# Will this change to a Trainium2 kernel pass its check?

The kernel runs 3 model parts in a row (gte, moonl, ernie) on the 8 cores of one Trainium2 chip. It is written with Tile and Bass and kept as a source tree under src/, which a build step joins into one file. The check builds it, runs it in the instruction-level simulator with the race detector on, and compares the outputs with a reference. The source before the change passes.

## The change

~~~diff
--- a/src/moonl/loads.py
+++ b/src/moonl/loads.py
@@ -12,7 +12,7 @@
     return out
 def out_w(k):
     wo = k.ins["moonl_w_o"][:, :].rearrange("(h r x) d -> h x r d", h=2, r=8)
-    return [x for pair in zip(*(pieces("mwo", k.m.mwo[64 * h : 64 * h + 64], wo[h], 2) for h in range(2))) for x in pair]
+    return [x for pair in zip(*(pieces("mwo", k.m.mwo[64 * h : 64 * h + 64], wo[h], 4) for h in range(2))) for x in pair]
 def gate_w(k):
     return pieces("mwg", k.m.mwg[:], by_row(k, "moonl_w_gate"), 1)
 def up_w(k):
--- a/src/schedule.py
+++ b/src/schedule.py
@@ -30,17 +30,16 @@
 def loads(k):
     s, gate = k.s, stream.gate
     gwu, gwd = g_loads.up_w(k), g_loads.down_w(k)
-    mwg, mwu, mwd = m_loads.gate_w(k), m_loads.up_w(k), m_loads.down_w(k)
-    items = g_loads.own(k) + m_loads.queries(k) + gwu[:4]
-    items += [gate(s.s_mix, SENT)] + gwu[4:] + m_loads.latent(k) + gwd[:4]
-    items += [gate(s.s_x1, SENT)] + gwd[4:] + m_loads.out_w(k) + mwd[:2]
-    items += [gate(s.up, 4)] + mwg[:2]
-    items += [gate(s.s_part, SENT)] + mwg[2:] + mwu[:3]
-    items += [gate(s.s_lat, 4 * SENT)] + mwu[3:] + mwd[2:]
-    items += [gate(s.s_mmix, SENT)] + e_loads.keys(k)
-    items += [gate(s.s_h2, SENT)] + e_loads.values(k) + e_loads.proj(k)
-    items += [gate(s.up, 7)] + e_loads.out_w(k)
-    items += [gate(s.s_mpart, SENT), gate(s.s_y, SENT)] + e_loads.mlp_w(k)
+    mwd, kc, ewo = m_loads.down_w(k), e_loads.keys(k), e_loads.out_w(k)
+    items = g_loads.own(k) + m_loads.queries(k) + gwu[:2]
+    items += [gate(s.s_mix, SENT)] + gwu[2:] + gwd[:3]
+    items += [gate(s.s_x1, SENT)] + gwd[3:] + m_loads.latent(k) + m_loads.out_w(k)
+    items += [gate(s.s_part, SENT), gate(s.up, 4)] + m_loads.gate_w(k)
+    items += [gate(s.s_lat, 4 * SENT)] + m_loads.up_w(k) + mwd[:2]
+    items += [gate(s.s_mmix, SENT)] + mwd[2:] + kc[:3]
+    items += [gate(s.s_h2, SENT)] + kc[3:] + e_loads.proj(k)
+    items += [gate(s.up, 7)] + ewo[:2]
+    items += [gate(s.s_mpart, SENT), gate(s.s_y, SENT)] + e_loads.values(k) + ewo[2:] + e_loads.mlp_w(k)
     return items
 def sp(k):
     nc, s = k.nc, k.s
~~~

## Review

The diff reorders the weight loads in loads(k) of src/schedule.py and splits the out_w pieces of src/moonl/loads.py by 4 instead of 2. The first question, from the hunk itself: who consumes this list, on which engine does it run, and what else stands in the schedule around it?

~~~text
$ cat -n src/schedule.py | sed -n '1,80p'
1	from types import SimpleNamespace
2	from src.common import arena, attention, consts, params, sems, stream
3	from src.common import exchange, warm
4	from src.common.exchange import FIRST_GOT, SENT
5	from src.ernie import attn as e_attn
6	from src.ernie import keys as e_keys
7	from src.ernie import loads as e_loads
8	from src.ernie import mlp as e_mlp
9	from src.ernie import oproj as e_oproj
10	from src.ernie import plan as e_plan
11	from src.ernie import qkv as e_qkv
12	from src.gte import attn as g_attn
13	from src.gte import loads as g_loads
14	from src.gte import mlp as g_mlp
15	from src.gte import oproj as g_oproj
16	from src.gte import plan as g_plan
17	from src.gte import qkv as g_qkv
18	from src.gte import rows as g_rows
19	from src.gte import turn as g_turn
20	from src.moonl import attn as m_attn
21	from src.moonl import inp as m_inp
22	from src.moonl import lift as m_lift
23	from src.moonl import loads as m_loads
24	from src.moonl import mlp as m_mlp
25	from src.moonl import oproj as m_oproj
26	from src.moonl import plan as m_plan
27	from src.moonl import proj as m_proj
28	from src.moonl import reorder as m_reorder
29	from src.moonl import rows as m_rows
30	def loads(k):
31	    s, gate = k.s, stream.gate
32	    gwu, gwd = g_loads.up_w(k), g_loads.down_w(k)
33	    mwg, mwu, mwd = m_loads.gate_w(k), m_loads.up_w(k), m_loads.down_w(k)
34	    items = g_loads.own(k) + m_loads.queries(k) + gwu[:4]
35	    items += [gate(s.s_mix, SENT)] + gwu[4:] + m_loads.latent(k) + gwd[:4]
36	    items += [gate(s.s_x1, SENT)] + gwd[4:] + m_loads.out_w(k) + mwd[:2]
37	    items += [gate(s.up, 4)] + mwg[:2]
38	    items += [gate(s.s_part, SENT)] + mwg[2:] + mwu[:3]
39	    items += [gate(s.s_lat, 4 * SENT)] + mwu[3:] + mwd[2:]
40	    items += [gate(s.s_mmix, SENT)] + e_loads.keys(k)
41	    items += [gate(s.s_h2, SENT)] + e_loads.values(k) + e_loads.proj(k)
42	    items += [gate(s.up, 7)] + e_loads.out_w(k)
43	    items += [gate(s.s_mpart, SENT), gate(s.s_y, SENT)] + e_loads.mlp_w(k)
44	    return items
45	def sp(k):
46	    nc, s = k.nc, k.s
47	    first = g_loads.inputs(k) + g_loads.out_w(k) + g_loads.gate_w(k)
48	    stream.issue(k, first, window=sems.RING)
49	    k.pid = nc.sync.partition_id()
50	    rest = loads(k)
51	    k.at = stream.places(first + rest)
52	    stream.issue(k, rest, len(first))
53	    for arrived, n, done in ((s.l0, 2, s.done0), (s.l1, 4, s.done1)):
54	        nc.sync.wait_ge(s.rw, n)
55	        nc.sync.wait_ge(arrived, FIRST_GOT)
56	        nc.sync.nop().then_inc(done, 1)
57	def pool(k):
58	    nc, s = k.nc, k.s
59	    consts.pool(k)
60	    g_qkv.pool_zeros(k)
61	    consts.pool_loads(k)
62	    g_turn.pool(k)
63	    g_qkv.pool(k)
64	    exchange.hello(k)
65	    attention.pool(k, k.ga)
66	    g_attn.pool(k)
67	    g_oproj.pool(k)
68	    for t in range(8):
69	        m_reorder.pool(k, t)
70	    m_inp.pool(k)
71	    g_mlp.pool(k)
72	    m_proj.pool(k)
73	    m_lift.pool(k)
74	    g_rows.pool(k)
75	    attention.pool(k, k.ma)
76	    e_mlp.clear(k)
77	    m_attn.pool(k)
78	    m_oproj.pool(k)
79	    m_mlp.pool(k)
80	    m_rows.pool(k)
~~~

Lines 30-52 of src/schedule.py show the list issued by sp(k) through stream.issue and k.at built by stream.places; the waits after it, lines 53-56, stand in sp(k) itself. From the import of stream at line 2: how do gate, issue, places and the ring semaphores count pieces and gates?

~~~text
$ cat -n src/common/stream.py | sed -n '1,60p'
1	from src.common.sems import RING
2	WINDOW = 4
3	def load(name, dst, src):
4	    return (name, dst, src)
5	def gate(sem, count):
6	    return (None, sem, count)
7	def places(items):
8	    at = {}
9	    for i, (name, _, _) in enumerate(x for x in items if x[0]):
10	        at.setdefault(name, []).append(i)
11	    return at
12	def issue(k, items, i=0, window=WINDOW):
13	    sp, ring = k.nc.sync, k.s.ring
14	    for name, a, b in items:
15	        if name is None:
16	            sp.wait_ge(a, b)
17	            continue
18	        for j in (i - RING, i - window):
19	            if j >= 0 and (j == i - window or window < RING):
20	                sp.wait_ge(ring[j % RING], 16 * (j // RING + 1))
21	        sp.dma_start(a, b).then_inc(ring[i % RING], 16)
22	        i += 1
23	def landed(k, engine, name):
24	    for i in k.at[name][-RING:]:
25	        engine.wait_ge(k.s.ring[i % RING], 16 * (i // RING + 1))
26	def pieces(name, dst, src, tiles):
27	    n = dst.shape[1]
28	    return [load(name, dst[:, t : min(t + tiles, n)], src[:, t : min(t + tiles, n)]) for t in range(0, n, tiles)]
29	def by_row(k, name):
30	    return k.ins[name][:, :].rearrange("(t p) n -> p t n", p=128)
~~~

The list runs on nc.sync, as line 49 and lines 53-56 of src/schedule.py suggest. The first hunk is in src/moonl/loads.py: which pieces does each moonl load function return, and which tiles do they fill?

~~~text
$ cat -n src/moonl/loads.py | sed -n '1,50p'
1	from concourse import bass
2	from src.common.stream import by_row, load, pieces
3	def queries(k):
4	    return pieces("mwq", k.m.wq9[:, 1:9].rearrange("p t j n -> p t (j n)"), by_row(k, "moonl_w_q"), 1)
5	def latent(k):
6	    m, ins = k.m, k.ins
7	    out = pieces("mwkv", m.wkv[:], by_row(k, "moonl_w_kv"), 8)
8	    lift = ins["moonl_w_lift"][:, :].rearrange("(t p) (h r x) -> r p t h x", p=128, h=2, r=8)[bass.ds(k.pid, 1)]
9	    out += [load("mlift", m.lift[:, t], lift[:, :, t].squeeze(0)) for t in range(2)]
10	    for j, name in enumerate(("cos", "sin")):
11	        out.append(load("mtab", m.tab[:, j, :], ins[f"moonl_{name}"][:, :].rearrange("(i r) d -> r i d", r=8)[bass.ds(k.pid, 1)].squeeze(0)))
12	    return out
13	def out_w(k):
14	    wo = k.ins["moonl_w_o"][:, :].rearrange("(h r x) d -> h x r d", h=2, r=8)
15	    return [x for pair in zip(*(pieces("mwo", k.m.mwo[64 * h : 64 * h + 64], wo[h], 2) for h in range(2))) for x in pair]
16	def gate_w(k):
17	    return pieces("mwg", k.m.mwg[:], by_row(k, "moonl_w_gate"), 1)
18	def up_w(k):
19	    return pieces("mwu", k.m.mwu[:], by_row(k, "moonl_w_up"), 1)
20	def down_w(k):
21	    m, src = k.m, by_row(k, "moonl_w_down")
22	    return pieces("mwd", m.mwd[:, 0:4], src[:, 0:4], 2) + pieces("mwd", m.mwd[:, 4:11], src[:, 4:11], 2)
~~~

src/common/stream.py lines 12-25 show that with the default window each load waits for piece i-4 and piece i-RING, where these exist (the first list, with window=RING, for piece i-RING alone), and landed waits for the last RING pieces of a name. src/moonl/loads.py line 15 makes mwo pieces per half. Both files leave out where tiles lie. From the names m.mwo and k.m: where is memory placed?

~~~text
$ grep -rnE 'arena\.|alloc|def plan|RING|SENT =' src
src/schedule.py:48:    stream.issue(k, first, window=sems.RING)
src/schedule.py:151:    k = SimpleNamespace(tc=tc, nc=nc, ins=ins, outs=outs, s=sems.make(tc), bank=arena.Banks(nc), tables=consts.tables(nc))
src/schedule.py:152:    k.c, k.g, k.m, k.e = (arena.place(nc, p) for p in (consts.PLAN, g_plan.PLAN, m_plan.PLAN, e_plan.PLAN))
src/common/arena.py:10:    return SimpleNamespace(**{n: nc.alloc_sbuf_tensor_at(n, list(shape), dtype, offset=off) for n, (off, shape, dtype) in plan.items()})
src/common/arena.py:23:        self.all = nc.alloc_psum_tensor("banks", [P, 8 * BANK], F32)
src/common/stream.py:1:from src.common.sems import RING
src/common/stream.py:18:        for j in (i - RING, i - window):
src/common/stream.py:19:            if j >= 0 and (j == i - window or window < RING):
src/common/stream.py:20:                sp.wait_ge(ring[j % RING], 16 * (j // RING + 1))
src/common/stream.py:21:        sp.dma_start(a, b).then_inc(ring[i % RING], 16)
src/common/stream.py:24:    for i in k.at[name][-RING:]:
src/common/stream.py:25:        engine.wait_ge(k.s.ring[i % RING], 16 * (i // RING + 1))
src/common/exchange.py:3:SENT = 16
src/common/sems.py:2:RING = 12
src/common/sems.py:17:    s = SimpleNamespace(**{n: tc.alloc_semaphore(n) for n in NAMES})
src/common/sems.py:18:    s.ring = [tc.alloc_semaphore(f"ring{i}") for i in range(RING)]
~~~

The memory is placed at fixed offsets from consts.PLAN, g_plan.PLAN, m_plan.PLAN and e_plan.PLAN (src/schedule.py line 152, arena.py line 10). From those plan names: what offset and shape does each tile of gte have?

~~~text
$ grep -rnE '^.*[A-Za-z(\[{]' src/gte/plan.py
1:from src.common.arena import ACTS, ACTS_END, KB, LAND, W0, W1, W2, W3, stack
2:from src.common.isa import BF, F32, P
3:KEEP = stack(LAND, LAND + 16 * KB, ("land0", (80, 8, 768), BF), ("recv", (40, 8, 192), BF))
4:MLP = stack(W0, W1, ("wg", (P, 6, 1536), BF), ("wu", (P, 6, 1536), BF))
5:WO = stack(W1, W2, ("woA", (P, 4, 768), BF), ("woB", (P, 2, 768), BF))
6:WD = stack(W3 - 18 * KB, W3, ("wd", (P, 12, 768), BF))
7:IN = stack(
8:    W2, W3,
9:    ("x", (P, 5, 768), BF), ("cs", (P, 2, 5, 32), BF), ("cs4", (P, 5, 2, 128), BF), ("wq", (P, 6, 192), BF), ("wk", (P, 6, 192), BF), ("wv", (P, 6, 192), BF),
10:    ("wqh", (P, 6, 2, 128), BF), ("wkh", (P, 6, 2, 128), BF), ("bv", (1, 192), BF), ("xT", (P, 6, 640), BF),
12:ATT = stack(
13:    ACTS, ACTS_END,
14:    ("mix", (64, 5, 192), BF), ("cosT", (P, 640), BF), ("sinT", (P, 640), BF), ("raw", (P, 3, 2, 320), BF), ("q", (P, 2, 320), BF), ("qm", (P, 640), BF), ("kk", (P, 2, 640), BF), ("t", (P, 2, 2, 320), BF),
15:    ("v", (P, 5, 3, 65), BF), ("pT", (P, 2, 5, 320), BF), ("diag", (P, 8, 128), BF), ("mx", (P, 8), F32), ("rc", (64, 2, 5), F32),
17:OWN = stack(ACTS_END - 3 * KB, ACTS_END, ("xo", (80, 768), BF), ("xoT", (P, 6, 80), BF))
18:ACT = stack(
19:    ACTS + 1920, ACTS_END - 3 * KB,
20:    ("y0T", (P, 6, 80), BF), ("rows", (80, 768), BF), ("zb", (P, 6, 80), BF), ("z", (P, 6, 80), F32), ("c", (P, 6, 80), F32), ("xg", (P, 6, 80), F32), ("sq", (P, 6, 80), BF),
21:    ("rs", (P, 80), F32), ("x1", (P, 6, 80), F32), ("x1T", (P, 2, 6, 80), BF), ("act", (P, 2, 480), F32), ("hid", (P, 12, 160), BF), ("part", (P, 480), BF),
22:    ("psum", (P, 480), BF), ("u", (P, 480), F32), ("mT", (P, 6, 80), BF),
24:PLAN = {**KEEP, **MLP, **WO, **WD, **IN, **ATT, **OWN, **ACT}
~~~

Line 152 of src/schedule.py names m_plan.PLAN as one of four placements. From that name: what offset and shape does each moonl tile have?

~~~text
$ grep -rnE '^.*[A-Za-z(\[{]' src/moonl/plan.py
1:from src.common.arena import ACTS, ACTS_END, END, KB, LAND, LAND_END, W0, W1, W2, W3, stack
2:from src.common.isa import BF, F32, P
3:KEEP = stack(LAND + 16 * KB, LAND_END, ("land1", (64, 8, 1024), BF), ("latA", (P, 8, 2, 64), BF), ("krA", (96, 8, 64), BF), ("qA", (96, 8, 128), BF))
4:MLP = stack(W0, W1, ("mwg", (P, 8, 1408), BF), ("mwu", (P, 8, 1408), BF))
5:OUT = stack(W1, W3, ("mwo", (P, 8, 1024), BF), ("mwd", (P, 11, 1024), BF))
6:IN = stack(W3, END, ("wq9", (P, 9, 12, 128), BF), ("wkv", (P, 8, 288), BF), ("lift", (P, 2, 2, 128), BF), ("tab", (64, 2, 16), BF), ("tab8", (64, 2, 8, 16), BF))
7:BASE = ACTS + 1920 + 960 + 1536
8:ATT = stack(
9:    BASE, ACTS_END,
10:    ("msq", (P, 6, 64), BF), ("mxg", (P, 8, 64), F32), ("mrs", (P, 64), F32), ("h", (P, 8, 64), BF), ("csT", (P, 2, 64), BF), ("qn", (P, 8, 64), BF), ("qr", (P, 2, 2, 64), BF),
11:    ("mt", (P, 4, 2, 64), F32), ("kt", (64, 4, 16), F32), ("ss", (64, 1), F32), ("junk", (64, 256), BF), ("lat", (64, 256), BF), ("kr", (64, 32), BF), ("latT", (P, 2, 64), BF),
12:    ("krT", (96, 64), BF), ("latP", (P, 2, 512), BF), ("mq", (96, 2, 512), BF), ("mk", (96, 2, 512), BF), ("mv", (P, 4, 2, 65), BF), ("mpT", (P, 2, 4, 512), BF),
13:    ("mdiag", (P, 8, 128), BF), ("mmx", (P, 8), F32), ("mrc", (P, 2, 4), F32), ("mix", (P, 4, 128), BF),
15:ACT = stack(
16:    BASE, ACTS_END,
17:    ("mixR", (64, 8, 128), BF), ("x2", (P, 8, 64), F32), ("xg2", (P, 8, 64), F32), ("rs2", (P, 64), F32), ("h2", (P, 2, 8, 64), BF),
18:    ("mact", (P, 2, 512), F32), ("mhid", (P, 11, 128), BF), ("mpart", (P, 512), BF), ("mrecv", (P, 512), BF), ("y1T", (P, 8, 64), BF),
20:LATE = {**stack(ACT["xg2"][0], ACT["rs2"][0], ("mu", (P, 512), F32)), **stack(ACT["mact"][0], ACT["mhid"][0], ("mrows", (64, 1024), BF)),
21:        **stack(ACT["mpart"][0], ACT["y1T"][0], ("sq2", (P, 8, 64), BF), ("mixT", (P, 8, 64), BF))}
22:ACT_END = ACT["y1T"][0] + 1024
23:PLAN = {**KEEP, **MLP, **OUT, **IN, **ATT, **ACT, **LATE}
~~~

Line 152 of src/schedule.py names e_plan.PLAN too. From that name: what offset and shape does each ernie tile have, above all those filled by keys, values, proj and out_w?

~~~text
$ grep -rnE '^.*[A-Za-z(\[{]' src/ernie/plan.py
1:from src.common.arena import ACTS_END, END, KB, W0, W1, W3, stack
2:from src.common.isa import BF, F32, P
3:from src.moonl import plan as moonl
4:LATER = moonl.KEEP["latA"][0]
5:KEEP = {**stack(LATER, LATER + 2 * KB, ("h2R", (24, 1024), BF)), **stack(LATER + 2 * KB, LATER + 5 * KB, ("parts", (P, 8, 192), BF)), **stack(LATER + 5 * KB, LATER + 6 * KB, ("x2A", (P, 8, 24), F32))}
6:CACHE = stack(W3, END, ("kc", (P, 6, 11, 128), BF), ("vc", (P, 6, 11, 128), BF))
7:TURNED = stack(moonl.ACT_END, ACTS_END, ("kT", (P, 66, 128), BF))
8:PROJ = {**stack(W1, W1 + 16 * KB, ("ewq", (P, 8, 1024), BF)), **stack(W1 + 38 * KB, W3, ("ewk", (P, 8, 128), BF), ("ewv", (P, 8, 128), BF))}
9:MLP = stack(W0, W1, ("ewo", (P, 8, 1024), BF), ("ewg", (P, 8, 384), BF), ("ewu", (P, 8, 384), BF), ("ewd", (P, 3, 1024), BF))
10:PARTNER = stack(moonl.BASE, moonl.ACT["x2"][0], ("x6", (P, 2, 8, 3), BF), ("xoR", (P, 8, 3), F32))
11:ACTS = stack(
12:    moonl.ACT["x2"][0], moonl.ACT["mact"][0],
13:    ("esq", (P, 2, 8, 3), BF), ("exg", (P, 2, 8, 3), F32), ("ers", (P, 6), F32), ("eh6", (P, 2, 8, 3), BF), ("qk", (P, 10, 6), F32), ("et", (P, 9, 6), F32), ("eq6", (P, 9, 6), BF),
14:    ("m1", (P, 48), F32), ("m2", (P, 48), F32), ("m3", (48, 1), F32), ("dg", (48, 48), BF), ("pT", (P, 11, 48), BF), ("pn", (P, 48), F32), ("pvn", (P, 48), F32), ("tot", (P, 48), F32),
15:    ("emix", (P, 48), BF), ("xoS", (P, 8, 3), F32), ("ex2", (P, 8, 3), F32), ("esq2", (P, 8, 3), BF), ("exg2", (P, 8, 3), F32), ("ers2", (P, 3), F32), ("eh2", (P, 8, 3), BF), ("h2A", (P, 8, 24), BF),
16:    ("eact", (P, 72), F32), ("ehid", (P, 3, 24), BF), ("epart", (P, 192), BF), ("yT", (P, 8, 24), BF),
18:ROWS = {**stack(moonl.ACT["mhid"][0], moonl.ACT["mpart"][0], ("erows", (24, 1024), BF)), **stack(moonl.ACT["mact"][0] + 2 * KB, moonl.ACT["mhid"][0], ("hrow", (3, 1024), BF))}
19:PLAN = {**KEEP, **CACHE, **TURNED, **PROJ, **MLP, **PARTNER, **ACTS, **ROWS}
~~~

The three plans show overlays: wg/wu, mwg/mwu and ewo..ewd share W0-W1; mwo/mwd share W1-W3 with woA, woB, IN, wd and ewq; kc/vc share W3-END with wq9, wkv, lift, tab and tab8. Hazards: a load that overwrites a live tile, a per-piece index broken by the mwo split, and a gate that waits on work needing a later load (latent past s_x1, mwd past s_mmix, kc[3:] past s_h2, vc past s_mpart and s_y). From landed and k.at: where does each name get waited for?

~~~text
$ grep -rnE 'landed\(|k\.at\b|places\(' src
src/gte/turn.py:20:        landed(k, pe, f"x{tile}")
src/gte/turn.py:38:    landed(k, pe, "xo")
src/gte/turn.py:77:    landed(k, nc.gpsimd, "cos")
src/gte/turn.py:79:    landed(k, nc.gpsimd, "sin")
src/gte/mlp.py:16:    landed(k, pe, "gwg")
src/gte/mlp.py:17:    landed(k, pe, "gwu")
src/gte/mlp.py:20:    landed(k, pe, "gwd")
src/gte/qkv.py:32:    landed(k, pe, "wv")
src/gte/qkv.py:33:    landed(k, pe, "bv")
src/gte/qkv.py:80:        landed(k, pool, name)
src/gte/oproj.py:11:    landed(k, pe, "gwo")
src/ernie/mlp.py:9:        landed(k, pe, name)
src/ernie/attn.py:28:    landed(k, pe, "vc")
src/ernie/qkv.py:20:        landed(k, pe, name)
src/ernie/oproj.py:11:    landed(k, pe, "ewo")
src/ernie/keys.py:9:        landed(k, pe, "kc")
src/moonl/proj.py:9:    landed(k, pe, "mwkv")
src/moonl/mlp.py:10:    landed(k, pe, "mwg")
src/moonl/mlp.py:11:    landed(k, pe, "mwu")
src/moonl/mlp.py:15:    landed(k, pe, "mwd")
src/moonl/reorder.py:7:        landed(k, dve, "mwq")
src/moonl/reorder.py:16:        landed(k, pool, "mwq")
src/moonl/lift.py:11:    landed(k, pe, "mlift")
src/moonl/inp.py:33:    landed(k, pool, "mtab")
src/moonl/oproj.py:12:    landed(k, pe, "mwo")
src/schedule.py:51:    k.at = stream.places(first + rest)
src/common/stream.py:7:def places(items):
src/common/stream.py:23:def landed(k, engine, name):
src/common/stream.py:24:    for i in k.at[name][-RING:]:
~~~

The plans fixed the overlays; the order of gates is the other side. From the gate semaphores of the diff (s_mix, s_x1, s_part, s_lat, s_mmix, s_h2, s_mpart, s_y and up): who increments each and who else waits?

~~~text
$ grep -rnE 's_mix|s_x1|s_part|s_lat|s_mmix|s_h2|s_mpart|s_y|s\.up\b' src
src/gte/mlp.py:49:    exchange.to_partner(k, g.psum[:], g.part[:], s.xp1, s.s_part)
src/gte/attn.py:45:    exchange.to_all(k, k.g.recv[:], k.g.mix[:], k.s.xa, k.s.s_mix, "rearrange", "R (S j) x n -> S (x j) R n", j=8)
src/gte/oproj.py:48:    exchange.to_partner(k, g.x1T[:, 1], g.x1T[:, 0], s.xx1, s.s_x1)
src/ernie/keys.py:19:        engine.wait_ge(s.s_mmix, SENT)
src/moonl/proj.py:68:    for sem in (s.s_mix, s.s_x1, s.s_part):
src/moonl/proj.py:71:    exchange.to_all(k, m.krA[64:96], m.krT[64:96, :], s.xk, s.s_lat, "repeat", "R p f -> S p R f")
src/moonl/proj.py:73:    exchange.to_all(k, m.latA[:].rearrange("p r t n -> p r (t n)"), m.latT[:].rearrange("p t n -> p (t n)"), s.xl, s.s_lat, "repeat", "R p f -> S p R f")
src/moonl/proj.py:75:    exchange.to_all(k, m.qA[0:64], m.qn[:], s.xn, s.s_lat, "rearrange", "R (h d) S n -> S d R (h n)", h=2)
src/moonl/proj.py:77:    exchange.to_all(k, m.qA[64:96], m.qr[:].rearrange("p x h n -> p x (h n)"), s.xr, s.s_lat, "rearrange", "R (S d) x c -> S (x d) R c", d=16)
src/moonl/mlp.py:48:    exchange.to_partner(k, k.m.mrecv[:], k.m.mpart[:], k.s.xp2, k.s.s_mpart)
src/moonl/mlp.py:50:    exchange.to_partner(k, k.e.x6[:, 1], k.e.x6[:, 0], k.s.xy, k.s.s_y)
src/moonl/attn.py:45:    k.nc.gpsimd.wait_ge(k.s.s_lat, 4 * SENT)
src/moonl/attn.py:47:    exchange.to_all(k, m.mixR[:], m.mix[:], k.s.xm, k.s.s_mmix, "rearrange", "R (S i) b n -> S (b i) R n", i=16)
src/moonl/oproj.py:45:    exchange.to_partner(k, k.m.h2[:, 1], k.m.h2[:, 0], k.s.xx2, k.s.s_h2)
src/schedule.py:35:    items += [gate(s.s_mix, SENT)] + gwu[4:] + m_loads.latent(k) + gwd[:4]
src/schedule.py:36:    items += [gate(s.s_x1, SENT)] + gwd[4:] + m_loads.out_w(k) + mwd[:2]
src/schedule.py:37:    items += [gate(s.up, 4)] + mwg[:2]
src/schedule.py:38:    items += [gate(s.s_part, SENT)] + mwg[2:] + mwu[:3]
src/schedule.py:39:    items += [gate(s.s_lat, 4 * SENT)] + mwu[3:] + mwd[2:]
src/schedule.py:40:    items += [gate(s.s_mmix, SENT)] + e_loads.keys(k)
src/schedule.py:41:    items += [gate(s.s_h2, SENT)] + e_loads.values(k) + e_loads.proj(k)
src/schedule.py:42:    items += [gate(s.up, 7)] + e_loads.out_w(k)
src/schedule.py:43:    items += [gate(s.s_mpart, SENT), gate(s.s_y, SENT)] + e_loads.mlp_w(k)
src/common/mlp.py:7:    for w, bank, sem in ((wg, g % 2, s.gt), (wu, 2 + g % 2, s.up)):
src/common/mlp.py:24:    dve.wait_ge(s.up, g0 + g + 1)
src/common/sems.py:13:    "s_mix", "s_x1", "s_part", "s_lat", "s_mmix", "s_h2", "s_mpart", "s_y",
~~~

Lines 57-80 of src/schedule.py give the order of the pool engine up to m_rows.pool. The remaining lines of the same file hold the other engines: which order do they give to the oproj, proj, lift, keys and attn stages that stand before each send?

~~~text
$ cat -n src/schedule.py | sed -n '80,158p'
80	    m_rows.pool(k)
81	    e_oproj.pool(k)
82	    e_mlp.pool(k)
83	    nc.gpsimd.wait_ge(s.sent, 7 * SENT)
84	def pe(k):
85	    k.pid_pe = k.nc.tensor.partition_id()
86	    k.nc.tensor.wait_ge(k.s.ones, 1)
87	    warm.keep(k, 4, 7)
88	    g_turn.pe(k)
89	    g_qkv.pe(k)
90	    g_attn.pe(k, k.ga)
91	    g_turn.pe_own(k)
92	    params.pe(k)
93	    g_oproj.pe(k)
94	    g_mlp.pe(k)
95	    m_inp.pe(k)
96	    m_proj.pe(k)
97	    g_rows.pe(k)
98	    m_lift.pe(k)
99	    m_attn.pe(k, k.ma)
100	    m_oproj.pe(k)
101	    m_mlp.pe(k, lambda g: [e_keys.pe(k, n) for n in range(3 * g, 3 * g + 3)])
102	    e_qkv.pe(k)
103	    e_attn.pe(k)
104	    m_rows.pe(k)
105	    e_oproj.pe(k)
106	    e_mlp.pe(k)
107	    e_mlp.finish_pe(k)
108	def act(k):
109	    consts.act_loads(k)
110	    k.nc.scalar.preload_act_table_set("natural_log_exp_and_others")
111	    g_turn.act(k)
112	    g_qkv.act(k)
113	    attention.act(k, k.ga)
114	    g_turn.act_own(k)
115	    g_oproj.act(k)
116	    g_mlp.act(k)
117	    m_inp.act(k)
118	    m_proj.act(k)
119	    m_lift.act(k)
120	    attention.act(k, k.ma)
121	    m_oproj.act(k)
122	    m_mlp.act(k, lambda g: [e_keys.take(k, n) for n in range(3 * g, 3 * g + 3) if n % 2])
123	    e_qkv.act(k)
124	    e_attn.act(k)
125	    e_oproj.act(k)
126	    e_mlp.act(k)
127	    e_mlp.finish_act(k)
128	def dve(k):
129	    k.pid_dve = k.nc.vector.partition_id()
130	    g_turn.dve(k)
131	    g_qkv.dve(k)
132	    attention.dve(k, k.ga)
133	    params.dve(k)
134	    g_oproj.dve(k)
135	    g_mlp.dve(k, lambda g: [m_reorder.dve(k, t) for t in (2 * g, 2 * g + 1)])
136	    m_inp.dve(k)
137	    m_proj.dve(k)
138	    g_rows.dve(k)
139	    m_lift.dve(k)
140	    attention.dve(k, k.ma)
141	    m_oproj.dve(k)
142	    m_mlp.dve(k, lambda g: [e_keys.take(k, n) for n in range(3 * g, 3 * g + 3) if n % 2 == 0])
143	    e_qkv.dve(k)
144	    e_attn.dve(k)
145	    m_rows.dve(k)
146	    e_oproj.dve(k)
147	    e_mlp.dve(k)
148	    e_mlp.finish_dve(k)
149	def run(tc, ins, outs):
150	    nc = tc.nc
151	    k = SimpleNamespace(tc=tc, nc=nc, ins=ins, outs=outs, s=sems.make(tc), bank=arena.Banks(nc), tables=consts.tables(nc))
152	    k.c, k.g, k.m, k.e = (arena.place(nc, p) for p in (consts.PLAN, g_plan.PLAN, m_plan.PLAN, e_plan.PLAN))
153	    s = k.s
154	    k.ga, k.ma = g_attn.describe(k), m_attn.describe(k)
155	    placed = [t[:] for part in (k.c, k.g, k.m, k.e) for t in vars(part).values()] + [k.bank.all[:]]
156	    rows = {s.done0: k.g.land0[:], s.done1: k.m.land1[:]}
157	    done = {(sem, 1): [t] for sem, t in rows.items()} | {(s.done2, 2): [t for t in placed if all(t.tensor.name != r.tensor.name for r in rows.values())]}
158	    with tc.tile_critical(name="layers", done=done):
~~~

The greps show landed waits whole names, with k.at used at stream.py line 24 and built at schedule.py line 51 alone, so no per-piece index exists. pe(k) runs e_keys inside m_mlp, and e_attn (vc) after it; s_y and s_mpart are sent at src/moonl/mlp.py lines 48-50. From those lines: what must finish before these sends, and does any of it need vc, ewo or an ernie stage?

~~~text
$ cat -n src/moonl/mlp.py | sed -n '1,60p'
1	from src.common import exchange, mlp, norms
2	from src.common.exchange import GOT
3	from src.common.isa import ALU
4	from src.common.stream import landed
5	from src.moonl.config import CFG
6	def pe(k, between):
7	    pe, m, s = k.nc.tensor, k.m, k.s
8	    pe.wait_ge(s.no, 5)
9	    pe.wait_ge(s.xx2, GOT)
10	    landed(k, pe, "mwg")
11	    landed(k, pe, "mwu")
12	    for g in range(3):
13	        mlp.up_pe(k, CFG, m.h2[:], m.mwg, m.mwu, g, 4)
14	    between(0)
15	    landed(k, pe, "mwd")
16	    mlp.down_pe(k, CFG, m.mhid, m.mwd, 1, 4, 4)
17	    between(1)
18	    mlp.down_pe(k, CFG, m.mhid, m.mwd, 0, 5, 4)
19	    between(2)
20	def act(k, between):
21	    act, m, s = k.nc.scalar, k.m, k.s
22	    act.preload_act_table(CFG.FUNC)
23	    for g in range(3):
24	        mlp.up_act(k, CFG, m.mact, g, 4)
25	    between(0)
26	    act.preload_act_table_set(norms.TABLES)
27	    act.wait_ge(s.dn, 3)
28	    act.copy(m.mpart[:], k.bank.f32(4, 512)).then_inc(s.pt, 1)
29	    between(1)
30	    between(2)
31	def dve(k, between):
32	    dve, m, s = k.nc.vector, k.m, k.s
33	    x6 = k.e.x6
34	    for g in range(3):
35	        mlp.up_dve(k, CFG, m.mact, m.mhid, g, 4)
36	    between(0)
37	    between(1)
38	    dve.wait_ge(s.xp2, GOT)
39	    dve.tensor_tensor(m.mu[:], m.x2[:].rearrange("p t n -> p (t n)"), m.mrecv[:], op=ALU.add).then_inc(s.su, 1)
40	    dve.wait_ge(s.su, 2)
41	    dve.wait_ge(s.dn, 4)
42	    first = lambda ap: ap.rearrange("p (t n) -> p t n", t=8)[:, :, 0:3]
43	    dve.tensor_tensor(x6[:, 0], first(k.bank.f32(5, 512)), first(m.mu[:]), op=ALU.add).then_inc(s.y3, 1)
44	    between(2)
45	    dve.tensor_tensor(m.y1T[:].rearrange("p t n -> p (t n)"), k.bank.f32(5, 512), m.mu[:], op=ALU.add).then_inc(s.y1, 1)
46	def pool(k):
47	    k.nc.gpsimd.wait_ge(k.s.pt, 2)
48	    exchange.to_partner(k, k.m.mrecv[:], k.m.mpart[:], k.s.xp2, k.s.s_mpart)
49	    k.nc.gpsimd.wait_ge(k.s.y3, 1)
50	    exchange.to_partner(k, k.e.x6[:, 1], k.e.x6[:, 0], k.s.xy, k.s.s_y)
~~~

Lines 46-50 show that s_mpart and s_y follow pt at 2 and y3. The s_mpart send reads m.mpart, the s_y send reads e.x6, which line 43 forms from bank 5 and m.mu. Of the ernie stages, this file names none; the key turning passed in as between stands among these steps, and it needs kc and no vc. From the diff's values, keys and out_w: who else writes or reads kc, vc and ewo, and how are the pieces of ewo cut?

~~~text
$ grep -rnE '\bvc\b|\bkc\b|ewo|"ew|def (to_partner|to_all)|trigger|prepare|remote|gwu|gwd|m\.(mwo|mwd|mwg|mwu|wkv|lift|tab)\b' src
src/gte/mlp.py:17:    landed(k, pe, "gwu")
src/gte/mlp.py:20:    landed(k, pe, "gwd")
src/gte/loads.py:22:    return pieces("gwu", k.g.wu[:], by_row(k, "gte_w_up"), 1)
src/gte/loads.py:24:    return pieces("gwd", k.g.wd[:], by_row(k, "gte_w_down"), 2)
src/ernie/mlp.py:8:    for name in ("ewg", "ewu", "ewd"):
src/ernie/attn.py:28:    landed(k, pe, "vc")
src/ernie/attn.py:35:            last = pe.matmul(k.bank.f32(1, COLS)[:, 8 * j : 8 * j + 8], e.vc[:, j, t, :], e.pT[:, t, 8 * j : 8 * j + 8], start=t == 0, stop=t == NK - 1)
src/ernie/plan.py:6:CACHE = stack(W3, END, ("kc", (P, 6, 11, 128), BF), ("vc", (P, 6, 11, 128), BF))
src/ernie/plan.py:8:PROJ = {**stack(W1, W1 + 16 * KB, ("ewq", (P, 8, 1024), BF)), **stack(W1 + 38 * KB, W3, ("ewk", (P, 8, 128), BF), ("ewv", (P, 8, 128), BF))}
src/ernie/plan.py:9:MLP = stack(W0, W1, ("ewo", (P, 8, 1024), BF), ("ewg", (P, 8, 384), BF), ("ewu", (P, 8, 384), BF), ("ewd", (P, 3, 1024), BF))
src/ernie/loads.py:9:    return cache(k, "kc", k.e.kc, "ernie_k_past")
src/ernie/loads.py:11:    return cache(k, "vc", k.e.vc, "ernie_v_past")
src/ernie/loads.py:14:    small = pieces("ewk", e.ewk[:], by_row(k, "ernie_w_k"), 8) + pieces("ewv", e.ewv[:], by_row(k, "ernie_w_v"), 8)
src/ernie/loads.py:15:    return small + pieces("ewq", e.ewq[:], by_row(k, "ernie_w_q"), 2)
src/ernie/loads.py:17:    return pieces("ewo", k.e.ewo[:], by_row(k, "ernie_w_o"), 2)
src/ernie/loads.py:20:    up = pieces("ewg", e.ewg[:], by_row(k, "ernie_w_gate"), 4) + pieces("ewu", e.ewu[:], by_row(k, "ernie_w_up"), 4)
src/ernie/loads.py:21:    return up + pieces("ewd", e.ewd[:], by_row(k, "ernie_w_down"), 3)
src/ernie/qkv.py:19:    for name in ("ewk", "ewv", "ewq"):
src/ernie/oproj.py:11:    landed(k, pe, "ewo")
src/ernie/oproj.py:15:            last = pe.matmul(out(k)[:, m, :], e.ewo[:, g, m * 128 : m * 128 + 128], e.emix[:, g::8], start=g == 0, stop=g == 7)
src/ernie/keys.py:9:        landed(k, pe, "kc")
src/ernie/keys.py:13:        last = pe.transpose(bank(k, g)[:, 128 * x : 128 * x + 128], e.kc[:, n // 11, n % 11, :], k.c.id[:])
src/moonl/proj.py:14:            last = pe.matmul(ps, m.h[:, t, :], m.wkv[:, t, cols], start=t == 0, stop=t == 7)
src/moonl/proj.py:55:    rotate(dve, s.rk, 0, (m.kr[:, 0:16], m.kr[:, 16:32]), pk[:, 0:16], pk[:, 16:32], m.tab[:, 0, :], m.tab[:, 1, :], [m.kt[:, j] for j in range(4)])
src/moonl/mlp.py:13:        mlp.up_pe(k, CFG, m.h2[:], m.mwg, m.mwu, g, 4)
src/moonl/mlp.py:16:    mlp.down_pe(k, CFG, m.mhid, m.mwd, 1, 4, 4)
src/moonl/mlp.py:18:    mlp.down_pe(k, CFG, m.mhid, m.mwd, 0, 5, 4)
src/moonl/lift.py:15:            last = pe.matmul(k.bank.f32(h, 512, rows=(0, 64)), m.lift[:, t, h, 0:64], m.latP[:, t, :], start=t == 0, stop=t == 1)
src/moonl/lift.py:21:                             m.lift[:, t, :, 64:128], start=t == 0, stop=t == 1)
src/moonl/loads.py:7:    out = pieces("mwkv", m.wkv[:], by_row(k, "moonl_w_kv"), 8)
src/moonl/loads.py:9:    out += [load("mlift", m.lift[:, t], lift[:, :, t].squeeze(0)) for t in range(2)]
src/moonl/loads.py:11:        out.append(load("mtab", m.tab[:, j, :], ins[f"moonl_{name}"][:, :].rearrange("(i r) d -> r i d", r=8)[bass.ds(k.pid, 1)].squeeze(0)))
src/moonl/loads.py:15:    return [x for pair in zip(*(pieces("mwo", k.m.mwo[64 * h : 64 * h + 64], wo[h], 2) for h in range(2))) for x in pair]
src/moonl/loads.py:17:    return pieces("mwg", k.m.mwg[:], by_row(k, "moonl_w_gate"), 1)
src/moonl/loads.py:19:    return pieces("mwu", k.m.mwu[:], by_row(k, "moonl_w_up"), 1)
src/moonl/loads.py:22:    return pieces("mwd", m.mwd[:, 0:4], src[:, 0:4], 2) + pieces("mwd", m.mwd[:, 4:11], src[:, 4:11], 2)
src/moonl/inp.py:34:    pool.tensor_copy(m.tab8[:], spread(m.tab[:], 2, 8)).then_inc(s.mt8, 1)
src/moonl/oproj.py:24:            last = pe.matmul(out(k)[:, j, :], m.mwo[:, r, j * 128 : j * 128 + 128], m.mixT[:, r, :], start=r == 0, stop=r == 7)
src/schedule.py:32:    gwu, gwd = g_loads.up_w(k), g_loads.down_w(k)
src/schedule.py:34:    items = g_loads.own(k) + m_loads.queries(k) + gwu[:4]
(48 lines in all)
~~~

The last grep showed vc read at ernie/attn.py 35 after landed at 28, kc read at keys.py 13 after landed at 9, and ewo in two-tile pieces. It printed no body of to_partner and stopped at 40 of 48 lines, so the start of a send was not shown. Also open: m.tab is read at proj.py 55, while the printed wait for mtab is inp.py 33. Does the changed kernel pass the check?

## Verdict

1. The change reorders loads on the sync engine, mostly to later gates, and halves the mwo piece count.
2. Counts: k.at is rebuilt from the new list (schedule.py 51), landed waits whole names (stream.py 23-25), and issue waits i-4 and i-RING (18-20). No index depends on the split.
3. Overwrites: mwg, all formerly behind up 4 and only partly behind s_part, now waits for s_part as a whole; mwu waits for s_lat, mwd for s_lat or s_mmix, vc for s_mpart and s_y. mwo keeps s_x1, kc starts at s_mmix, ewq keeps s_h2, ewo keeps up 7. The diff gives no tile an earlier gate.
4. Blocking: the pool and PE run g_oproj, which sends x1, before m_proj, so wkv may follow s_x1. The pool calls g_oproj, which sends x1, before m_inp waits for mtab. The s_h2 send stands in m_oproj, before the keys inside m_mlp. s_mpart and s_y (moonl/mlp.py 46-50) need pt and y3, hence at most keys, while vc is first waited for in e_attn. No cycle was found; the body of to_partner was not read.
5. Heaviest risk, open: mtab formerly preceded gwd pieces whose waits covered it, and now follows them. DVE reads m.tab at proj.py 55. The pool's wait and mt8 (inp.py 33-34) likely reach it through the m_inp stage on PE, but no wait on mt8 was printed. Weighed as likely ordered, so the kernel passes.

Forecast: passes.

## The check

~~~text
tile_stack_gte_moonl_ernie.py: 43 modules, 1691 lines
Relative error of output 0 in the simulator: 3.661e-03
Relative error of output 1 in the simulator: 6.452e-03
Relative error of output 2 in the simulator: 8.163e-03
1 passed
~~~

## What the pass rests on

The check passed, with relative errors 3.661e-03, 6.452e-03 and 8.163e-03; it did not show how the read of mtab is ordered. The change moves the vc loads behind s_mpart and s_y, just ahead of their use. From ernie/attn.py lines 28 and 35 printed before: what does PE wait for before it reads vc, and would anything other than landed order that read?

~~~text
$ cat -n src/ernie/attn.py | sed -n '1,60p'
1	from src.common.isa import ACT, ALU, AX, spread
2	from src.common.stream import landed
3	from src.ernie.config import COLS, NK, SCALE, SEQ, SPLIT
4	PARTS = ((3, 0, SPLIT), (4, SPLIT, NK - SPLIT))
5	def bank(k, part):
6	    b, _, n = PARTS[part]
7	    return k.bank.f32(b, COLS * n).rearrange("p (t c) -> p t c", c=COLS)
8	def pe(k):
9	    pe, e, s = k.nc.tensor, k.e, k.s
10	    pe.wait_ge(s.er, 3)
11	    pe.wait_ge(s.kev_d, 5)
12	    pe.wait_ge(s.kev_a, 4)
13	    new = k.bank.f32(5, COLS)
14	    for j in range(SEQ):
15	        q = e.eq6[:, 0:8, j]
16	        pe.matmul(new[:, 8 * j : 8 * j + 8], e.eq6[:, 8, j : j + 1].to_broadcast([128, 128]), q, start=j == 0, stop=j == SEQ - 1)
17	    for part, (_, first, n) in enumerate(PARTS):
18	        for t in range(n):
19	            for j in range(SEQ):
20	                last = pe.matmul(bank(k, part)[:, t, 8 * j : 8 * j + 8], e.kT[:, 11 * j + first + t, :], e.eq6[:, 0:8, j], start=t == 0 and j == 0, stop=t == n - 1 and j == SEQ - 1)
21	        last.then_inc(s.es, 1)
22	    pe.wait_ge(s.em, 4)
23	    pe.transpose(k.bank.f32(6, 128, rows=(0, COLS)), e.m1[:], k.c.id_f[:]).then_inc(s.emp, 1)
24	    pe.wait_ge(s.em, 6)
25	    for part, (_, _, n) in enumerate(PARTS):
26	        pe.matmul(bank(k, part), k.c.ones[:COLS, :], spread(e.dg[:], 1, n), start=False, stop=True, skip_group_check=True).then_inc(s.emp, 1)
27	    pe.matmul(new, k.c.ones[:COLS, :], e.dg[:], start=False, stop=True, skip_group_check=True).then_inc(s.emp, 1)
28	    landed(k, pe, "vc")
29	    pe.wait_ge(s.ew, 2)
30	    for t in range(NK):
31	        last = pe.matmul(k.bank.f32(0, COLS), k.c.ones[:], e.pT[:, t, :], start=t == 0, stop=t == NK - 1)
32	    last.then_inc(s.ev, 1)
33	    for j in range(SEQ):
34	        for t in range(NK):
35	            last = pe.matmul(k.bank.f32(1, COLS)[:, 8 * j : 8 * j + 8], e.vc[:, j, t, :], e.pT[:, t, 8 * j : 8 * j + 8], start=t == 0, stop=t == NK - 1)
36	    last.then_inc(s.ev, 1)
37	def act(k):
38	    act, e, s = k.nc.scalar, k.e, k.s
39	    for part, (_, first, n) in enumerate(PARTS):
40	        act.wait_ge(s.emp, 2 + part)
41	        act.activation(e.pT[:, first : first + n, :], bank(k, part), ACT.Exp, scale=SCALE).then_inc(s.ew, 1)
42	    act.wait_ge(s.emp, 4)
43	    act.activation(e.pn[:], k.bank.f32(5, COLS), ACT.Exp, scale=SCALE).then_inc(s.ew, 1)
44	def dve(k):
45	    dve, e, s = k.nc.vector, k.e, k.s
46	    for part, dst in enumerate((e.m1, e.m2)):
47	        dve.wait_ge(s.es, part + 1)
48	        dve.tensor_reduce(dst[:], bank(k, part).rearrange("p t c -> p c t"), axis=AX.X, op=ALU.max).then_inc(s.em, 1)
49	    dve.wait_ge(s.em, 1)
50	    dve.tensor_tensor(e.m1[:], e.m1[:], k.bank.f32(5, COLS), op=ALU.max).then_inc(s.em, 1)
51	    dve.wait_ge(s.em, 3)
52	    dve.tensor_tensor(e.m1[:], e.m1[:], e.m2[:], op=ALU.max).then_inc(s.em, 1)
53	    dve.wait_ge(s.emp, 1)
54	    dve.tensor_reduce(e.m3[:], k.bank.f32(6, 128, rows=(0, COLS)), axis=AX.X, op=ALU.max).then_inc(s.em, 1)
55	    dve.wait_ge(s.em, 5)
56	    dve.tensor_scalar(e.dg[:], k.c.id[:COLS, :COLS], e.m3[:], -1.0, op0=ALU.mult, op1=ALU.mult).then_inc(s.em, 1)
57	    groups = lambda ap: ap.rearrange("p (j g) -> p j g", g=8)
58	    dve.wait_ge(s.ew, 3)
59	    dve.tensor_tensor(groups(e.pvn[:]), groups(e.pn[:]), spread(e.qk[:, 9, :], 2, 8), op=ALU.mult).then_inc(s.en, 1)
60	    dve.wait_ge(s.ev, 1)
~~~

The landed wait at ernie/attn.py line 28 is one candidate. The stage before it in pe(k) is e_qkv, whose line 20 waits for ewk, ewv and ewq. What else does that stage wait for on PE, and do those waits reach pieces issued after s_y?

~~~text
$ cat -n src/ernie/qkv.py | sed -n '1,60p'
1	from src.common.consts import col
2	from src.common.exchange import GOT
3	from src.common.isa import ACT, ALU, cast, spread
4	from src.common.norms import act_rstd
5	from src.common.stream import landed
6	def act(k):
7	    act, e, s = k.nc.scalar, k.e, k.s
8	    act.wait_ge(s.y3, 1)
9	    act.wait_ge(s.xy, GOT)
10	    act.activation(e.esq[:], e.x6[:], ACT.Square).then_inc(s.nq, 1)
11	    act.wait_ge(s.ns, 7)
12	    act_rstd(k, k.bank.f32(0, 6), 1024, k.c.eps[:, 1:2], 4, e.ers[:])
13	def pe(k):
14	    pe, e, s = k.nc.tensor, k.e, k.s
15	    pe.wait_ge(s.nq, 5)
16	    for t in range(8):
17	        last = pe.matmul(k.bank.f32(0, 6).rearrange("p (s n) -> p s n", s=2), k.c.ones[:], e.esq[:, :, t, :], start=t == 0, stop=t == 7)
18	    last.then_inc(s.ns, 1)
19	    for name in ("ewk", "ewv", "ewq"):
20	        landed(k, pe, name)
21	    pe.wait_ge(s.no, 6)
22	    ps = k.bank.f32(1, 60).rearrange("p (j s n) -> p j s n", j=10, s=2)
23	    for j in range(10):
24	        w, first = ((e.ewq, 128 * j), (e.ewk, 0), (e.ewv, 0))[max(0, j - 7)]
25	        for t in range(8):
26	            last = pe.matmul(ps[:, j], w[:, t, first : first + 128], e.eh6[:, :, t, :], start=t == 0, stop=t == 7)
27	    last.then_inc(s.eq, 1)
28	    pe.wait_ge(s.er, 1)
29	    pe.matmul(k.bank.f32(2, 54), k.c.swap_f[:], e.qk[:, 0:9].rearrange("p j n -> p (j n)"), start=True, stop=True).then_inc(s.erp, 1)
30	def dve(k):
31	    dve, e, s = k.nc.vector, k.e, k.s
32	    dve.wait_ge(s.y3, 1)
33	    dve.wait_ge(s.xy, GOT)
34	    dve.tensor_tensor(e.exg[:], e.x6[:], spread(cast(col(k, "ernie_g_a"), 3), 1, 2), op=ALU.mult).then_inc(s.ng, 1)
35	    dve.wait_ge(s.ng, 5)
36	    dve.wait_ge(s.nr, 5)
37	    dve.tensor_tensor(e.eh6[:], e.exg[:], spread(e.ers[:].rearrange("p (s n) -> p s n", s=2), 2, 8), op=ALU.mult).then_inc(s.no, 1)
38	    dve.wait_ge(s.eq, 1)
39	    dve.tensor_copy(e.qk[:].rearrange("p j n -> p (j n)"), k.bank.f32(1, 60)).then_inc(s.er, 1)
40	    dve.wait_ge(s.er, 1)
41	    dve.tensor_scalar(e.et[:], e.qk[:, 0:9], k.c.ecs[:, 0:1], None, op0=ALU.mult).then_inc(s.er, 1)
42	    dve.wait_ge(s.er, 2)
43	    dve.wait_ge(s.erp, 1)
44	    dve.scalar_tensor_tensor(e.eq6[:].rearrange("p j n -> p (j n)"), k.bank.f32(2, 54), k.c.ecs[:, 1:2], e.et[:].rearrange("p j n -> p (j n)"), op0=ALU.mult, op1=ALU.add).then_inc(s.er, 1)
~~~

Lines 8-36 of ernie/attn.py answer the question: PE waits on er, kev_d, kev_a, em and ew, and those guard queries, keys and scores. Line 28 is the printed wait on vc. In qkv.py lines 19-20, ewk, ewv and ewq come before vc in the list, so they cannot cover it. With line 28 gone, which detector reports the read at line 35?

The change issues the vc pieces after s_mpart and s_y, later than before. Line 28 of src/ernie/attn.py makes PE wait for the ring counts of those pieces before the matmuls at line 35 read vc. The waits around it come from score work, and the pieces that e_qkv waits for are issued earlier than vc. Without line 28 nothing printed orders the DMA writes before the PE reads, so the race detector should report vc; if a piece is not yet written, the read check may stop first.

~~~diff
--- a/src/ernie/attn.py
+++ b/src/ernie/attn.py
@@ -25,7 +25,6 @@
     for part, (_, _, n) in enumerate(PARTS):
         pe.matmul(bank(k, part), k.c.ones[:COLS, :], spread(e.dg[:], 1, n), start=False, stop=True, skip_group_check=True).then_inc(s.emp, 1)
     pe.matmul(new, k.c.ones[:COLS, :], e.dg[:], start=False, stop=True, skip_group_check=True).then_inc(s.emp, 1)
-    landed(k, pe, "vc")
     pe.wait_ge(s.ew, 2)
     for t in range(NK):
         last = pe.matmul(k.bank.f32(0, COLS), k.c.ones[:], e.pT[:, t, :], start=t == 0, stop=t == NK - 1)
~~~

The check should fail with a data race (RaceCondition) between a vc load issued by the sync engine and the PE matmul that reads vc in src/ernie/attn.py.

~~~text
tile_stack_gte_moonl_ernie.py: 43 modules, 1690 lines
E   concourse.bass_interp.WorkerRaceCondition: Worker process crashed during simulation: 1 (exit code 1), 2 (exit code 1), 3 (exit code 1), 4 (exit code 1), 5 (exit code 1), 6 (exit code 1), 7 (exit code 1), 8 (exit code 1)
E   Worker 1 raised bass_rust.RaceCondition: Single-core race (core 0)
E   READ(timed_kernel/vc_214) without proper synchronization with prior op WRITE(timed_kernel/vc_214) that updates ring4 to 128, but this READ only waited on ring4 >= 112. The prior op is SDMA packets on HWDGE queue of SP (qSPDynamicHW) engines 0,1,2,3,4,5,6,7,8,9,10,11,12,13,14,15 (#88 on engine 0).
E   Prior Instruction I-510 :  SP DMACopy wait:S[ring0]>=128 out=[dt.bfloat16@timed_kernel/vc_214_set:[[8448, 128], [1, 1408]], R64[SP_bcreg0_lo:SP_bcreg0_hi]] in=[dt.bfloat16@ernie_v_past_set:R[SP_tmp_6816][[1408, 128], [1, 1408]], R64[SP_bcreg0_lo:SP_bcreg0_hi]] queue=qSPDynamicHW mode=Copy oob_is_err=True cce_op=AluOpType.bypass single_packet=False ant_dge_precooked=True  update:S[ring4]+=16 layer=timed_kernel
E   Current Instruction I-5761 :  PE Matmult out=[dt.float32@banks_set+512:[[4096, 128], [1, 8]]] in=[dt.bfloat16@timed_kernel/pT_236_set:[[528, 128], [1, 8]], dt.bfloat16@timed_kernel/vc_214_set:[[8448, 128], [1, 128]]] start_tensor_calc=True stop_tensor_calc=False tile_size=(128, 128) tile_position=(0, 0)  layer=timed_kernel
E   Prior WRITE AP: PhysicalAccessPattern(ap=[[8448, 128], [1, 1408]], offset=0, dtype=dt.bfloat16, dynamic_ap_info=None, memref='timed_kernel/vc_214', memsetref='timed_kernel/vc_214_set', shape_register=None, bass_ap=None)
E   Current READ AP: PhysicalAccessPattern(ap=[[8448, 128], [1, 128]], offset=0, dtype=dt.bfloat16, dynamic_ap_info=None, memref='timed_kernel/vc_214', memsetref='timed_kernel/vc_214_set', shape_register=None, bass_ap=None)
E   Shadow view of prior WRITE:1682
E   Shadow view of current READ:1188
E   Prior Instruction Traceback:
E     File "test_sim_stack_gte_moonl_ernie.py", line 1161, in test_tile_stack_gte_moonl_ernie
E       _rtest()
E     File "test_sim_stack_gte_moonl_ernie.py", line 867, in test_tile_stack_gte_moonl_ernie
E       _ret = tile_stack_gte_moonl_ernie_kernel(tc, ins, outs)
E     File "src/main.py:6, in tile_stack_gte_moonl_ernie_kernel
E       schedule__run(tc, ins, outs)
E     File "src/schedule.py:159, in schedule__run
E       program(k)
E     File "src/schedule.py:51, in schedule__sp
E       common_stream__issue(k, rest, len(first))
E     File "src/common/stream.py:21, in common_stream__issue
E       sp.dma_start(a, b).then_inc(ring[i % common_sems__RING], 16)
E   Current Instruction Traceback:
E     File "test_sim_stack_gte_moonl_ernie.py", line 1161, in test_tile_stack_gte_moonl_ernie
E       _rtest()
E     File "test_sim_stack_gte_moonl_ernie.py", line 867, in test_tile_stack_gte_moonl_ernie
E       _ret = tile_stack_gte_moonl_ernie_kernel(tc, ins, outs)
E     File "src/main.py:6, in tile_stack_gte_moonl_ernie_kernel
E       schedule__run(tc, ins, outs)
E     File "src/schedule.py:159, in schedule__run
E       program(k)
E     File "src/schedule.py:102, in schedule__pe
E       ernie_attn__pe(k)
E     File "src/ernie/attn.py:34, in ernie_attn__pe
E       last = pe.matmul(k.bank.f32(1, ernie_config__COLS)[:, 8 * j : 8 * j + 8], e.vc[:, j, t, :], e.pT[:, t, 8 * j : 8 * j + 8], start=t == 0, stop=t == ernie_config__NK - 1)
E   caused by RuntimeError: in instruction I-5761: OpDebugInfo(OpDebugInfoData { op_name: None, tensorizer_id: None, filename: Some("tile_stack_gte_moonl_ernie.py"), lineno: Some(309), bass_funcname: Some("ernie_attn__pe"), kernel_name: Some("test_tile_stack_gte_moonl_ernie:timed_kernel"), 
E   (The other workers' errors are in this exception's `raised`, and on stderr.)
1 failed
~~~

## Why

k.at in src/schedule.py line 50 is built from the reordered list, so landed in src/common/stream.py lines 23-25 waits for the ring counts of the new vc positions. The changed kernel passed; without landed(k, pe, "vc") in src/ernie/attn.py it failed with RaceCondition: the PE read of vc had waited on ring4 >= 112 only, while the vc load raised ring4 to 128. That run isolates this one wait. The runs do not isolate the gates, the overlays, the mwo split, or what orders the DVE read of m.tab at src/moonl/proj.py line 55. In these runs the PE matmul on vc held with its wait on the ring counts of the vc pieces, and raced when that wait was removed and the other waits stayed.

Read before the verdict: src/schedule.py:1-80, src/common/stream.py:1-60, src/moonl/loads.py:1-50, src/schedule.py:80-158, src/moonl/mlp.py:1-60.
